# Will this change to a Trainium2 kernel pass its check?

The kernel runs 3 model parts in a row (fastc, vitl, phimoe) on the 8 cores of one Trainium2 chip. It is written with Tile and Bass and kept as a source tree under src/, which a build step joins into one file. The check builds it, runs it in the instruction-level simulator with the race detector on, and compares the outputs with a reference. The source before the change passes.

## The change

~~~diff
--- a/src/fastc/ffn.py
+++ b/src/fastc/ffn.py
@@ -9,11 +9,11 @@
 def up_tiles(m, f, up, tag, hT, banks):
     nc, pe, act, ticks = m.nc, m.pe, m.act, []
     for t in range(16):
-        b = banks.take()
+        b, w, c = banks.take(), up[t * len(up) // 16], t * 128 % (HIDDEN // len(up))
         ps = m.arena.bank(b)[:, 0 : GROUPS * ROWS].rearrange("p (g t) -> p g t", g=GROUPS)
         for i, k in enumerate(in_turn(4)):
             pe.wait(hT[0][k], hT[1][k])
-            last = nc.tensor.matmul(ps, lhsT=up[:, k, t * 128 : (t + 1) * 128], rhs=f.hT[:, :, k, :], start=i == 0, stop=i == 3)
+            last = nc.tensor.matmul(ps, lhsT=w[:, k, c : c + 128], rhs=f.hT[:, :, k, :], start=i == 0, stop=i == 3)
         act.wait(pe.did(last))
         ticks.append(act.did(nc.scalar.activation(out=f.hid[:, :, t, :], in_=ps, func=ACT.Silu, bias=f.cols(f"b_{tag}up", t))))
         banks.give(b, ticks[t])
@@ -45,7 +45,7 @@
             if g in now:
                 join(m, f, done, x, g, made, tail)
         meanwhile.end()
-        done.pe += [up, *down, f.rows, m.const.ident, m.const.pick, f.hid, m.arena.pairs[2]]
+        done.pe += [*up, *down, f.rows, m.const.ident, m.const.pick, f.hid, m.arena.pairs[2]]
         done.act += [columns.cols, f.hid]
         done.dve += [f.x, *s.own(), columns.cols]
         done.pool += [s.rstd, s.mv, m.const.half]
--- a/src/fastc/state.py
+++ b/src/fastc/state.py
@@ -47,11 +47,11 @@
         self.y0 = [at(f"fc_y0{j}", [ROWS, 512], BF16, S + 8192 + 1024 * j) for j in range(2)]
         self.cT = [at(f"fc_cT{j}", [128, 4, 80], BF16, MIX + 2112 + 640 * j) for j in range(2)]
         add = stream.add
-        self.f1up = add("f1up", 0, 0, v("w_f1up"))
+        self.f1up = [add(f"f1up{j}", 0, 4096 * j, v("w_f1up")[:, 512 * j : 512 * j + 512]) for j in range(4)]
         self.f1down = [add(f"f1down{j}", 1, 4096 * j, v("w_f1down")[512 * j : 512 * j + 512, :]) for j in range(4)]
         self.wq, self.wk, self.wv, self.wo = (add("fc_w" + c, 2, 4096 * j, v("w_" + c)) for j, c in enumerate("qkvo"))
         self.pw1, self.pw2 = add("pw1", 3, 0, v("w_pw1")), add("pw2", 3, 8192, v("w_pw2"))
-        self.f2up = add("f2up", 4, 0, v("w_f2up"))
+        self.f2up = [add("f2up", 4, 0, v("w_f2up"))]
         self.f2down = [add("f2down", 5, 0, v("w_f2down"))]
     def cols(self, key, k=0):
         return (self.early if key in KEYS_EARLY else self.late)(key, k)
~~~

## Review

The change splits f1up into four streamed tiles and makes f2up a one-entry list. Where in src/ are f1up, f2up, f1down, f2down and the stream object named, so that each reader and writer of these tiles can be opened?

~~~text
$ grep -rnE 'f1up|f2up|f1down|f2down|stream|Stream' src
src/vitl/state.py:5:from src.common.stream import RING_AT, SLOT
src/vitl/state.py:9:    def __init__(self, m, stream):
src/vitl/state.py:37:        self.raw, self.folded = (stream.place(n, 6, b, k, 384) for n, b, k in (("vl_raw", 0, 8), ("vl_folded", 6144, 4)))
src/vitl/state.py:39:        stream.load("vl_raw", 6, self.raw, [(self.raw[:, :, 128 * j : 128 * j + 128], i["vitl_w_" + k].rearrange("(k p) n -> p k n", p=128))
src/vitl/state.py:41:        self.wo = stream.add("vl_wo", 7, 0, i["vitl_w_o"])
src/vitl/state.py:42:        self.up = [stream.add(f"vl_up{j}", 8 + j, 0, i["vitl_w_up"][:, j * 1024 : (j + 1) * 1024]) for j in range(4)]
src/vitl/state.py:43:        self.down = [stream.add(f"vl_down{j}", 12 + j, 0, i["vitl_w_down"][j * 1024 : (j + 1) * 1024, :]) for j in range(4)]
src/schedule.py:3:from src.common.stream import Stream, hold
src/schedule.py:23:def fastc(m, f, v, h, stream):
src/schedule.py:24:    start(m, f, stream)
src/schedule.py:25:    ffn(m, f, f.xin, "f1", f.f1up, f.f1down, Meanwhile(m, f), then_norm(m, f, EPS), 3)
src/schedule.py:32:    stream.start(4, 5, 6, behind=(f.kT, f.V))
src/schedule.py:37:    stream.start(7, 8, 9, behind=(f.mix_got,))
src/schedule.py:40:        stream.start(10, 11)
src/schedule.py:41:        ffn(m, f, f.x, "f2", f.f2up, f.f2down, Fold(m, v), then_out(m, f), 9, now=(0,))
src/schedule.py:48:def vitl(m, f, v, h, stream, y0_all):
src/schedule.py:50:    stream.start(12, 13, behind=v.c_all)
src/schedule.py:52:    stream.start(14)
src/schedule.py:60:        stream.start(15, behind=(v.mix_got,))
src/schedule.py:63:    stream.start(16, 17)
src/schedule.py:78:    stream = Stream(m)
src/schedule.py:79:    f, v, h = Fastc(m, stream), Vitl(m, stream), Phimoe(m, stream)
src/schedule.py:81:        fastc(m, f, v, h, stream)
src/schedule.py:82:        vitl(m, f, v, h, stream, y0_all)
src/common/stream.py:9:class Stream:
src/common/exchange.py:14:def opened(m, outs, sends, stream=None):
src/common/exchange.py:15:    with m.tc.collective(replica_groups=EVERYONE, shared_outs=outs, sems=sends, stream=stream) as cc:
src/phimoe/state.py:4:from src.common.stream import RING, RING_AT, SLOT
src/phimoe/state.py:7:    def __init__(self, m, stream):
src/phimoe/state.py:41:        self.wq = stream.add("ph_wq", 16, 0, i["phimoe_w_q"])
src/phimoe/state.py:42:        self.wk, self.wv, self.wo = (stream.add("ph_w" + c, 17, b, i["phimoe_w_" + c]) for c, b in (("k", 0), ("v", 4096), ("o", 8192)))
src/fastc/start.py:3:from src.common.stream import hold
src/fastc/start.py:18:def load_rest(m, f, done, stream):
src/fastc/start.py:21:    stream.emit(done, 0, 1)
src/fastc/start.py:28:    stream.emit(done, 2, 3)
src/fastc/start.py:39:def start(m, f, stream):
src/fastc/start.py:48:        load_rest(m, f, done, stream)
src/fastc/state.py:5:KEYS_EARLY = ["g_f1", "b_f1", "b_f1up"]
src/fastc/state.py:6:KEYS = ["g_a", "b_a", "g_c", "b_c", "b_pw1", "g_dw", "b_dw", "g_f2", "b_f2", "b_f2up"]
src/fastc/state.py:7:ROW_KEYS = ["b_f1down", "b_v", "b_o", "b_pw1", "b_pw2", "b_f2down"]
(46 lines in all)
~~~

The grep listed schedule.py lines 25 and 41 as passing f1up and f2up to ffn, and start.py lines 21 and 28 as emitting slots 0 to 3. How does src/common/stream.py place a tile, split the transfer, choose a queue and order slots?

~~~text
$ cat -n src/common/stream.py | sed -n '1,80p'
1	from src.common.engines import section, whole
2	from src.common.names import BF16
3	SLOT = 16384
4	RING = 8
5	RING_AT = 61440
6	def hold(m, tensors):
7	    if tensors:
8	        m.nc.sync.keepalive_nop([m.nc.sync.lower_ap(whole(t)) for t in tensors])
9	class Stream:
10	    def __init__(self, m):
11	        self.m, self.loads = m, {}
12	    def add(self, name, slot, inner, src):
13	        t = self.place(name, slot, inner, src.shape[0] // 128, src.shape[1])
14	        self.load(name, slot, t, [(t[:, :, :], src.rearrange("(k p) n -> p k n", p=128))])
15	        return t
16	    def place(self, name, slot, inner, k, n):
17	        return self.m.arena.at(name, [128, k, n], BF16, RING_AT + (slot % RING) * SLOT + inner)
18	    def load(self, name, slot, tensor, moves):
19	        self.loads.setdefault(slot, []).append((name, tensor, moves))
20	    def start(self, *slots, behind=()):
21	        with section(self.m, "load") as done:
22	            hold(self.m, behind)
23	            self.emit(done, *slots)
24	            next(iter(done.more.values())).extend(behind)
25	    def emit(self, done, *slots):
26	        for s in slots:
27	            for name, tensor, moves in self.loads.pop(s):
28	                sem = self.m.tc.alloc_semaphore("in_" + name)
29	                for out, src in moves:
30	                    self.m.nc.sync.dma_start(out=out, in_=src).then_inc(sem, 16)
31	                done.more[(sem, 16 * len(moves))] = [tensor]
~~~

What does the whole of src/fastc/ffn.py do with up and down, and which engines are waited on at each step?

~~~text
$ cat -n src/fastc/ffn.py | sed -n '1,70p'
1	from src.common.consts import add_row
2	from src.common.engines import Banks, section
3	from src.common.names import ACT, ALU
4	from src.common.norms import Turner, in_turn
5	from src.common.warm import keep_warm
6	from src.fastc.config import GROUPS, HIDDEN, ROWS
7	def add_bias(m, out, rows, r, n):
8	    return m.nc.tensor.matmul(out, lhsT=rows[:, :], rhs=m.const.ident[:, r : r + 1].to_broadcast([128, n]), start=False, stop=True)
9	def up_tiles(m, f, up, tag, hT, banks):
10	    nc, pe, act, ticks = m.nc, m.pe, m.act, []
11	    for t in range(16):
12	        b = banks.take()
13	        ps = m.arena.bank(b)[:, 0 : GROUPS * ROWS].rearrange("p (g t) -> p g t", g=GROUPS)
14	        for i, k in enumerate(in_turn(4)):
15	            pe.wait(hT[0][k], hT[1][k])
16	            last = nc.tensor.matmul(ps, lhsT=up[:, k, t * 128 : (t + 1) * 128], rhs=f.hT[:, :, k, :], start=i == 0, stop=i == 3)
17	        act.wait(pe.did(last))
18	        ticks.append(act.did(nc.scalar.activation(out=f.hid[:, :, t, :], in_=ps, func=ACT.Silu, bias=f.cols(f"b_{tag}up", t))))
19	        banks.give(b, ticks[t])
20	    return ticks
21	def ffn(m, f, x, tag, up, down, meanwhile, tail, warm, now=(0, 1)):
22	    nc, pe, act, s = m.nc, m.pe, m.act, f.norm
23	    rows, columns = 16 // len(down), f.early if tag == "f1" else f.late
24	    row, at = f.row("b_" + tag + "down")
25	    with section(m, "ffn_" + tag) as done:
26	        meanwhile.before()
27	        turner, hT = Turner(m, done, f.hT, ROWS), []
28	        for g in range(GROUPS):
29	            turner.flip(lambda k: s.xn[g][0:ROWS, 128 * k : 128 * k + 128], 4)
30	            done.at(pe.now(), s.xn[g])
31	            keep_warm(m, 3 if g else warm, 3)
32	            hT.append(turner.scaled(f.hT[:, g, :, :], 4, lambda k: f.cols("g_" + tag, k), lambda k: f.cols("b_" + tag, k), alone=g == 0))
33	        meanwhile.emit()
34	        hid = up_tiles(m, f, up, tag, hT, Banks(m, (0, 1, 2, 3)))
35	        meanwhile.later(hid[1])
36	        done.at(pe.now(), f.hT, m.arena.pairs[0], m.arena.pairs[1])
37	        done.at(act.now(), m.arena.pairs[0], m.arena.pairs[1])
38	        for g in range(GROUPS):
39	            ps = m.arena.bank(4 + g)[0:ROWS, :]
40	            add_row(m, ps, row, at, ROWS)
41	            for k in range(16):
42	                pe.wait(hid[k])
43	                last = nc.tensor.matmul(ps, lhsT=f.hid[:, g, k, :], rhs=down[k // rows][:, k % rows, :], start=False, stop=k == 15)
44	            made = pe.did(last)
45	            if g in now:
46	                join(m, f, done, x, g, made, tail)
47	        meanwhile.end()
48	        done.pe += [up, *down, f.rows, m.const.ident, m.const.pick, f.hid, m.arena.pairs[2]]
49	        done.act += [columns.cols, f.hid]
50	        done.dve += [f.x, *s.own(), columns.cols]
51	        done.pool += [s.rstd, s.mv, m.const.half]
52	        meanwhile.last(done)
53	def join(m, f, done, x, g, made, tail):
54	    m.dve.wait(made)
55	    t = m.dve.did(m.nc.vector.scalar_tensor_tensor(f.x[:, g, :], m.arena.bank(4 + g)[0:ROWS, :], 0.5, x[:, g, :], ALU.mult, ALU.add))
56	    done.at(t, m.arena.pairs[2], x.tensor if hasattr(x, "tensor") else x)
57	    tail(done, g, t)
58	def then_norm(m, f, eps):
59	    def tail(done, g, tick):
60	        done.at(f.norm.norm(m, g, f.x[:, g, :], eps, tick), f.norm.xn[g])
61	    return tail
~~~

On which queues, in which order and behind which waits does src/fastc/start.py emit them?

~~~text
$ cat -n src/fastc/start.py | sed -n '1,70p'
1	from src.common.engines import section
2	from src.common.names import ACT, ALU
3	from src.common.stream import hold
4	from src.common.warm import keep_warm
5	from src.fastc.config import EPS, GROUPS, HALO, OWN, ROWS, TAPS
6	def load_first(m, f, done):
7	    nc, x, edge = m.nc, m.ins["fastc_x"], m.tc.alloc_semaphore("in_edges")
8	    in_x = m.tc.alloc_semaphore("in_x")
9	    q, pid, p = nc.sync, m.pid, nc.scalar.partition_id()
10	    for queue, out, first, n in ((q, f.xin[HALO:ROWS, 0, :], pid * OWN, 80), (nc.scalar, f.xin[0:80, 1, :], p * OWN + 80, 80),
11	                                 (q, f.xin[0:HALO, 0, :], ((pid + 7) & 7) * OWN + (OWN - HALO), HALO), (nc.scalar, f.xin[80:ROWS, 1, :], ((p + 1) & 7) * OWN, HALO)):
12	        queue.dma_start(out=out, in_=x[m.ds(first, n), :]).then_inc(in_x, 16)
13	    f.early.load(m, done, nc.scalar)
14	    f.taps.load(m, done, nc.scalar)
15	    table = nc.inline_tensor(m.np.array([[r > 0, r < 7] for r in range(8)], dtype="float32"), name="fc_edges")
16	    q.dma_start(out=f.mask[:, :], in_=table[m.ds(pid, 1), :].to_broadcast([128, 2])).then_inc(edge, 16)
17	    done.more.update({(in_x, 64): [f.xin], (edge, 16): [f.mask]})
18	def load_rest(m, f, done, stream):
19	    q, i = m.nc.sync, m.ins
20	    in_rows, in_angles = (m.tc.alloc_semaphore("in_" + k) for k in ("rows", "angles"))
21	    stream.emit(done, 0, 1)
22	    for k in f.row_at:
23	        m.nc.scalar.dma_start(out=f.row_in(k), in_=i["fastc_" + k][0:512].unsqueeze(0)).then_inc(in_rows, 16)
24	    r = f.late.n - 8
25	    f.late.load(m, done, q, [(f.late.rows[r : r + 8, 64 * c : 64 * c + 64], i["fastc_b_" + k].rearrange("(h e) -> h e", e=64)) for c, k in enumerate("qk")])
26	    for j, k in enumerate(("fastc_cos", "fastc_sin")):
27	        q.dma_start(out=f.angles[:, j, :, :], in_=i[k].rearrange("(g p) n -> p g n", p=80)).then_inc(in_angles, 16)
28	    stream.emit(done, 2, 3)
29	    done.more.update({(in_rows, 16 * len(f.row_at)): [f.rows], (in_angles, 32): [f.angles]})
30	def load_small(m, f, v, h):
31	    with section(m, "load_small") as done:
32	        hold(m, (f.mix_got,))
33	        in_out, q = m.tc.alloc_semaphore("in_out_rows"), m.nc.sync
34	        for k, t in f.bc.items():
35	            q.dma_start(out=t[:, :], in_=m.ins["fastc_" + k].unsqueeze(0).to_broadcast([ROWS, 512])).then_inc(in_out, 16)
36	        done.more[(in_out, 32)] = [*f.bc.values(), f.mix_got]
37	        v.load(m, done)
38	        h.load(m, done)
39	def start(m, f, stream):
40	    nc, pe, act, pool = m.nc, m.pe, m.act, m.pool
41	    with section(m, "zeros") as done:
42	        for t in (f.early.rows[:, :], f.late.rows[:, :], f.rows[:, :, :]):
43	            m.dve.did(nc.vector.memset(t, 0.0))
44	        done.at((m.dve, 1), f.early.rows)
45	        done.dve = [f.rows, f.late.rows]
46	    with section(m, "first_loads") as done:
47	        load_first(m, f, done)
48	        load_rest(m, f, done, stream)
49	    with section(m, "constants") as done:
50	        f.norm.clear(m)
51	        m.const.make(m)
52	        done.pool = [*m.const.all(), f.norm.mv]
53	    with section(m, "first_norm") as done:
54	        keep_warm(m, 11)
55	        pe.did(nc.tensor.matmul(m.arena.bank(0)[:, 0:128], lhsT=m.const.ident[:, :], rhs=m.const.ident[:, :], start=True, stop=True))
56	        act.did(nc.scalar.activation(out=f.rinv[:, 0:1], in_=m.const.half[0:ROWS, 0:1], func=ACT.Silu))
57	        for g, t in enumerate(f.norm.norm_both(m, [lambda g=g: (f.xin[:, g, :], None) for g in range(GROUPS)], EPS)):
58	            done.at(t, f.norm.xn[g])
59	        done.pe = [m.const.ident, m.const.pick, m.arena.pairs[0]]
60	        done.act = [m.const.half, f.rinv]
61	        done.dve = [f.xin, *f.norm.own()]
62	        done.pool = [m.const.half, f.norm.mv, f.norm.rstd]
63	class Meanwhile:
64	    def __init__(self, m, f):
65	        self.m, self.f = m, f
66	    def before(self):
67	        m, f = self.m, self.f
68	        ticks = [c.turn(m, bank, scaled) for c, bank, scaled in ((f.early, 5, ()), (f.taps, 4, (("taps", 0, 36, 0.5),)))]
69	        m.act.wait(ticks[0])
70	        m.dve.wait(ticks[1])
~~~

The grep showed only the key lists of src/fastc/state.py, not its placements. Where does src/fastc/state.py place the fastc tiles, and which ring slot does f1up use?

~~~text
$ cat -n src/fastc/state.py | sed -n '1,70p'
1	from src.common.columns import Columns
2	from src.common.names import BF16, F32
3	from src.common.norms import Norm
4	from src.fastc.config import BCAST, BROW, COLS, DIAG, GROUPS, HALO, HT, MASK, MIX, NORM, OWN, ROWS, S, TAPS, TRIG, WINDOW, X
5	KEYS_EARLY = ["g_f1", "b_f1", "b_f1up"]
6	KEYS = ["g_a", "b_a", "g_c", "b_c", "b_pw1", "g_dw", "b_dw", "g_f2", "b_f2", "b_f2up"]
7	ROW_KEYS = ["b_f1down", "b_v", "b_o", "b_pw1", "b_pw2", "b_f2down"]
8	class Fastc:
9	    def __init__(self, m, stream):
10	        at, i = m.arena.at, m.ins
11	        v = lambda k: i["fastc_" + k]
12	        self.early = Columns(m, "fc_early", [(k, v(k)) for k in KEYS_EARLY], COLS)
13	        self.late = Columns(m, "fc", [(k, v(k)) for k in KEYS], COLS + 384, spare=8)
14	        self.taps = Columns(m, "fc_taps", [("taps", v("taps").rearrange("j f -> (j f)"))], COLS + 1024)
15	        self.rows = at("fc_rows", [128, 2, 512], BF16, BROW)
16	        self.row_at = {k: (32 * (j % 4), j // 4) for j, k in enumerate(ROW_KEYS)}
17	        self.bc = {k: at("fc_bc_" + k, [ROWS, 512], BF16, BCAST + 1024 * j) for j, k in enumerate(["g_out", "b_out"])}
18	        self.x = at("fc_x", [ROWS, GROUPS, 512], F32, X)
19	        self.norm = Norm(m, "fc_n", ROWS, GROUPS, 512, NORM)
20	        self.hT = at("fc_hT", [128, GROUPS, 4, ROWS], BF16, HT)
21	        self.diag = at("fc_diag", [128, 4, TAPS, 128], BF16, DIAG)
22	        self.angles = at("fc_angles", [80, 2, 2, 32], BF16, BCAST + 3072)
23	        self.trig = at("fc_trig", [80, 2, 2, 4, 32], BF16, BCAST + 2048)
24	        self.trigT = at("fc_trigT", [128, 2, OWN], BF16, TRIG)
25	        self.rot = at("fc_rot", [128, 128], BF16, TRIG + 640)
26	        self.mask = at("fc_mask", [128, 2], F32, MASK)
27	        self.xin = at("fc_xin", [ROWS, GROUPS, 512], BF16, S)
28	        self.hid = at("fc_hid", [128, GROUPS, 16, ROWS], BF16, S + 2048)
29	        self.raw = at("fc_raw", [128, 2, 320], BF16, S)
30	        self.straight = at("fc_straight", [128, 2, 2 * OWN], BF16, S + 2560)
31	        self.turned = at("fc_turned", [128, 2, 2 * OWN], BF16, S + 3840)
32	        self.wqk = at("fc_wqk", [128, 4, 8, 2, 64], BF16, S + 8192)
33	        self.qk = at("fc_qk", [128, 8, OWN], BF16, S + 16384)
34	        self.v = [at(f"fc_v{j}", [80, 8, 64], BF16, S + 18944 + 1024 * j) for j in range(2)]
35	        self.qT = at("fc_qT", [128, HALO + 1280 + HALO], BF16, S + 20992)
36	        self.kT = at("fc_kT", [128, 1280], BF16, S + 23584)
37	        self.V = at("fc_V", [128, 10, 66], BF16, S + 26144)
38	        self.rest = at("fc_rest", [128, 2, 128], BF16, S + 27488)
39	        self.PT = [at(f"fc_PT{j}", [128, 10 * WINDOW + 48], BF16, S + 3456 * j) for j in range(2)]
40	        self.part = at("fc_part", [128, 10, 2], F32, S + 28000)
41	        self.top = at("fc_top", [128, 10], BF16, S + 28096)
42	        self.rinv = at("fc_rinv", [ROWS, 4], F32, S + 28128)
43	        self.mix_send = at("fc_mix_send", [ROWS, 8, GROUPS, 64], BF16, MIX)
44	        self.mix_got = at("fc_mix_got", [ROWS, GROUPS, 512], BF16, MIX + 2048)
45	        self.gate = at("fc_gate", [128, 4, WINDOW], F32, S)
46	        self.u = at("fc_u", [128, 4, 224], BF16, S + 2688)
47	        self.y0 = [at(f"fc_y0{j}", [ROWS, 512], BF16, S + 8192 + 1024 * j) for j in range(2)]
48	        self.cT = [at(f"fc_cT{j}", [128, 4, 80], BF16, MIX + 2112 + 640 * j) for j in range(2)]
49	        add = stream.add
50	        self.f1up = add("f1up", 0, 0, v("w_f1up"))
51	        self.f1down = [add(f"f1down{j}", 1, 4096 * j, v("w_f1down")[512 * j : 512 * j + 512, :]) for j in range(4)]
52	        self.wq, self.wk, self.wv, self.wo = (add("fc_w" + c, 2, 4096 * j, v("w_" + c)) for j, c in enumerate("qkvo"))
53	        self.pw1, self.pw2 = add("pw1", 3, 0, v("w_pw1")), add("pw2", 3, 8192, v("w_pw2"))
54	        self.f2up = add("f2up", 4, 0, v("w_f2up"))
55	        self.f2down = [add("f2down", 5, 0, v("w_f2down"))]
56	    def cols(self, key, k=0):
57	        return (self.early if key in KEYS_EARLY else self.late)(key, k)
58	    def qk_bias(self, h):
59	        c = self.late.n - 8 + h
60	        return self.late.cols[:, c : c + 1]
61	    def gate_bias(self, t):
62	        return self.cols("b_pw1", 4 + t)
63	    def row_in(self, key):
64	        p, c = self.row_at[key]
65	        return self.rows[p : p + 1, c, :]
66	    def row(self, key):
67	        p, c = self.row_at[key]
68	        return self.rows[:, c, :], p // 32
~~~

Four files showed: stream.py lines 25 to 31 give each added tile its own semaphore on the sync queue; start.py line 21 emits slots 0 and 1; ffn.py line 48 releases up; state.py places f1up at slot 0. Hazards: index range against HIDDEN, overlap of the four tiles, release for the later slot 8, semaphore supply, and the section's waits. What does src/common/engines.py do with done.pe and done.more?

~~~text
$ cat -n src/common/engines.py | sed -n '1,80p'
1	from contextlib import contextmanager
2	class Line:
3	    def __init__(self, sem, engine):
4	        self.engine, self.sem, self.n, self.seen = engine, sem, 0, {}
5	    def did(self, ins):
6	        ins.then_inc(self.sem, 1)
7	        self.n += 1
8	        return self, self.n
9	    def wait(self, *ticks):
10	        for tick in ticks:
11	            if tick is None:
12	                continue
13	            line, n = tick
14	            if self.seen.get(line, 0) < n:
15	                self.engine.wait_ge(line.sem, n)
16	                self.seen[line] = n
17	    def now(self):
18	        return self, self.n
19	class Done:
20	    def __init__(self):
21	        self.pe, self.act, self.dve, self.pool, self.more = [], [], [], [], {}
22	    def at(self, tick, *tensors):
23	        line, n = tick
24	        self.more.setdefault((line.sem, n), []).extend(tensors)
25	@contextmanager
26	def section(m, name):
27	    lines = {"pe": m.pe, "act": m.act, "dve": m.dve, "pool": m.pool}
28	    for line in lines.values():
29	        line.n, line.seen = 0, {}
30	    done, table = Done(), {}
31	    with m.tc.tile_critical(name=name, done=table):
32	        yield done
33	        for key, line in lines.items():
34	            tensors = getattr(done, key)
35	            assert line.n > 0 or not tensors, (name, key)
36	            if line.n:
37	                table.setdefault((line.sem, line.n), []).extend(whole(t) for t in tensors)
38	        for key, tensors in done.more.items():
39	            table.setdefault(key, []).extend(whole(t) for t in tensors)
40	def whole(t):
41	    return t[(slice(None),) * len(t.shape)]
42	class Banks:
43	    def __init__(self, m, banks):
44	        self.m, self.banks, self.turn, self.free = m, banks, 0, {}
45	    def take(self):
46	        b = self.banks[self.turn % len(self.banks)]
47	        self.turn += 1
48	        self.m.pe.wait(self.free.get(b))
49	        return b
50	    def give(self, b, tick):
51	        self.free[b] = tick
~~~

engines.py lines 26 to 39 pass a table of (semaphore, count) to tile lists into tile_critical; those lines do not show the waits themselves, which the library sets. For the index range: what is HIDDEN, and which lines of src/fastc import or use it?

~~~text
$ grep -rnE 'HIDDEN|^S =|^S,|HT|GROUPS, |ROWS =|COLS|RING_AT|SLOT' src
src/main.py:3:EIGHT, HEADS = ("core_a", "core_b", "hbm"), ("core_a", "core_b")
src/main.py:5:    spec = {"fastc_cos": (EIGHT, None), "fastc_sin": (EIGHT, None), "phimoe_w_o": (None, EIGHT)}
src/main.py:7:        spec.update({"vitl_w_" + k: (None, EIGHT), "vitl_b_" + k: (EIGHT,), "phimoe_w_" + k: (None, HEADS)})
src/vitl/config.py:1:TOKENS, WIDTH, HIDDEN, HEADS = 1024, 1024, 4096, 16
src/vitl/config.py:6:COLS, SMALL = 208896, 209920
src/vitl/config.py:10:XB, B_DOWN, NORM, HT = 31744, 35840, 37888, 40096
src/vitl/state.py:5:from src.common.stream import RING_AT, SLOT
src/vitl/state.py:6:from src.vitl.config import (B_DOWN, B_O, C, C_ALL, COLS, HID, HT, KT, MIX_GOT, MIX_SEND, MIXT, NORM, OWN, PT, QT, SMALL,
src/vitl/state.py:12:        self.cols = Columns(m, "vl", [(k, i["vitl_" + k]) for k in keys], COLS)
src/vitl/state.py:17:        self.top = at("vl_top", [128, 16], BF16, COLS + 608)
src/vitl/state.py:18:        self.rinv = at("vl_rinv", [128, 4], F32, COLS + 640)
src/vitl/state.py:34:        self.hT = at("vl_hT", [128, 8, 128], BF16, HT)
src/vitl/state.py:38:        self.low = at("vl_low", [128, 384], F32, RING_AT + 6 * SLOT + 9216)
src/common/stream.py:3:SLOT = 16384
src/common/stream.py:5:RING_AT = 61440
src/common/stream.py:17:        return self.m.arena.at(name, [128, k, n], BF16, RING_AT + (slot % RING) * SLOT + inner)
src/phimoe/config.py:6:COLS, IDENT32, MASK = 210496, 210944, 211456
src/phimoe/state.py:4:from src.common.stream import RING, RING_AT, SLOT
src/phimoe/state.py:5:from src.phimoe.config import C_ALL, COLS, CT, IDENT32, LAST, MASK, MIX_ALL, MIX_ORD, NORM, OWN, ROWS, SMALL, SMALL_END, Y2, Y2_ALL
src/phimoe/state.py:9:        self.cols = Columns(m, "ph", [(k, i["phimoe_" + k]) for k in ("g_a", "b_a")], COLS, spare=2)
src/phimoe/state.py:14:        fixed = RING_AT + RING * SLOT
src/phimoe/state.py:18:        self.y1_all = at("ph_y1_all", [128, 8, 1024], BF16, RING_AT + 2 * SLOT)
src/fastc/config.py:1:TOKENS, WIDTH, HIDDEN, HEADS = 1280, 512, 2048, 8
src/fastc/config.py:5:OWN_ROWS = (slice(HALO, ROWS), slice(0, ROWS - HALO))
src/fastc/config.py:8:COLS, BROW, BCAST, X, MIX, NORM, HT, DIAG, TRIG, MASK, S = 2048, 4096, 6144, 9856, 13952, 18048, 20224, 21568, 30784, 32704, 32768
src/fastc/start.py:5:from src.fastc.config import EPS, GROUPS, HALO, OWN, ROWS, TAPS
src/fastc/state.py:4:from src.fastc.config import BCAST, BROW, COLS, DIAG, GROUPS, HALO, HT, MASK, MIX, NORM, OWN, ROWS, S, TAPS, TRIG, WINDOW, X
src/fastc/state.py:12:        self.early = Columns(m, "fc_early", [(k, v(k)) for k in KEYS_EARLY], COLS)
src/fastc/state.py:13:        self.late = Columns(m, "fc", [(k, v(k)) for k in KEYS], COLS + 384, spare=8)
src/fastc/state.py:14:        self.taps = Columns(m, "fc_taps", [("taps", v("taps").rearrange("j f -> (j f)"))], COLS + 1024)
src/fastc/state.py:18:        self.x = at("fc_x", [ROWS, GROUPS, 512], F32, X)
src/fastc/state.py:19:        self.norm = Norm(m, "fc_n", ROWS, GROUPS, 512, NORM)
src/fastc/state.py:20:        self.hT = at("fc_hT", [128, GROUPS, 4, ROWS], BF16, HT)
src/fastc/state.py:27:        self.xin = at("fc_xin", [ROWS, GROUPS, 512], BF16, S)
src/fastc/state.py:28:        self.hid = at("fc_hid", [128, GROUPS, 16, ROWS], BF16, S + 2048)
src/fastc/state.py:43:        self.mix_send = at("fc_mix_send", [ROWS, 8, GROUPS, 64], BF16, MIX)
src/fastc/state.py:44:        self.mix_got = at("fc_mix_got", [ROWS, GROUPS, 512], BF16, MIX + 2048)
src/fastc/conv.py:6:from src.fastc.config import EPS, GROUPS, HALO, ROWS, TAPS, WINDOW
src/fastc/ffn.py:6:from src.fastc.config import GROUPS, HIDDEN, ROWS
src/fastc/attend.py:5:from src.fastc.config import GROUPS, HALO, OWN, ROWS, WINDOW
(41 lines in all)
~~~

HIDDEN in src/fastc/config.py line 1 is 2048, so with four tiles t * 4 // 16 selects tile t // 4 and columns run within 512; with one tile the index is 0. That index hazard is closed once the shapes hold. By the placement in stream.py, 2-byte tiles [128, 4, 512] of 4096 bytes fill offsets 61440 to 77824 exactly, without mutual overlap. Which lines of the pages in docs/ speak of done tables and critical sections?

~~~text
$ grep -rnE 'done=|done table|tile_critical' docs
(library or docs, not printed)
~~~

The grep listed several lines between 118 and 160 of docs/trainium-docs/programming-models/02-tile.md, on critical sections. Which accesses does each engine wait for inside such a section, and is there a limit on semaphores?

~~~text
$ cat -n docs/trainium-docs/programming-models/02-tile.md | sed -n '116,172p'
(library or docs, not printed)
~~~

For a section with done=, the Tile page showed that Tile delays a body instruction behind prior work on its tensors, that later code depending on how the body used a listed tile waits for every value the tile is listed under, that alloc_sbuf_tensor_at placements sharing bytes under different names count as aliases, and that a hand-placed tensor missing from the list brings the drains back. The lines showed no limit on semaphores. In what order does src/schedule.py run the sections and start later slots over slot 0?

~~~text
$ cat -n src/schedule.py | sed -n '1,80p'
1	from src.common.exchange import aside, in_written_order, opened
2	from src.common.names import BF16
3	from src.common.stream import Stream, hold
4	from src.fastc import attend as fc_attend
5	from src.fastc.conv import conv
6	from src.fastc.config import EPS
7	from src.fastc.ffn import ffn, then_norm
8	from src.fastc.final import second_group, then_out, to_next, to_rows, turn_out
9	from src.fastc.qkv import queries_keys, to_heads, values, values_to_heads
10	from src.fastc.start import Meanwhile, load_small, start
11	from src.fastc.state import Fastc
12	from src.phimoe import attend as ph_attend
13	from src.phimoe.leave import leave, mix_to_all, y2_to_all
14	from src.phimoe.prepare import prepare
15	from src.phimoe.qkv import last_rows
16	from src.phimoe.qkv import to_rows as y1_to_rows
17	from src.phimoe.state import Phimoe
18	from src.vitl import attend as vl_attend
19	from src.vitl.enter import enter
20	from src.vitl.fold import Fold, fold_bias_now
21	from src.vitl.mlp import mlp, project
22	from src.vitl.state import Vitl
23	def fastc(m, f, v, h, stream):
24	    start(m, f, stream)
25	    ffn(m, f, f.xin, "f1", f.f1up, f.f1down, Meanwhile(m, f), then_norm(m, f, EPS), 3)
26	    with opened(m, [f.qT[0:64, :], f.kT[0:64, :]], 2) as cc:
27	        queries_keys(m, f)
28	        cc.send(*to_heads(f))
29	    with opened(m, [f.V[:, :, 0:64]], 3, "values") as cc:
30	        values(m, f)
31	        cc.send(*values_to_heads(f))
32	    stream.start(4, 5, 6, behind=(f.kT, f.V))
33	    with opened(m, [f.mix_got[:, :, :]], 1) as cc:
34	        fc_attend.attend(m, f)
35	        cc.send(fc_attend.to_owners(f))
36	    load_small(m, f, v, h)
37	    stream.start(7, 8, 9, behind=(f.mix_got,))
38	    with opened(m, [c[:, :, :, :] for c in v.c_all], 2) as cc:
39	        conv(m, f)
40	        stream.start(10, 11)
41	        ffn(m, f, f.x, "f2", f.f2up, f.f2down, Fold(m, v), then_out(m, f), 9, now=(0,))
42	        turn_out(m, f, 0)
43	        cc.send(to_next(f, v, 0))
44	        second_group(m, f)
45	        fold_bias_now(m, v)
46	        turn_out(m, f, 1)
47	        cc.send(to_next(f, v, 1))
48	def vitl(m, f, v, h, stream, y0_all):
49	    enter(m, v)
50	    stream.start(12, 13, behind=v.c_all)
51	    aside(m, (), *to_rows(f, y0_all))
52	    stream.start(14)
53	    v.load_late(m, y0_all)
54	    with opened(m, [v.mix_got[:, :, :]], 1) as cc:
55	        vl_attend.attend(m, v)
56	        cc.send(vl_attend.to_owners(v))
57	    m.nc.sync.dma_start(out=m.outs[0][:, :], in_=y0_all[:, :])
58	    project(m, v)
59	    with opened(m, [h.c_all[:, :, :]], 1) as cc:
60	        stream.start(15, behind=(v.mix_got,))
61	        mlp(m, v, h)
62	        cc.send(last_rows(h))
63	    stream.start(16, 17)
64	def phimoe(m, v, h):
65	    prepare(m, h)
66	    aside(m, (h.c_all,), y1_to_rows(v, h))
67	    with opened(m, [h.mix_all[:, :, :]], 1) as cc:
68	        ph_attend.attend(m, h)
69	        cc.send(mix_to_all(h))
70	    hold(m, (h.mix_all,))
71	    m.nc.sync.dma_start(out=m.outs[1][:, :].rearrange("(r p) f -> p r f", p=128), in_=h.y1_all[:, :, :])
72	    with opened(m, [h.y2_all[h.norm.p, :]], 1) as cc:
73	        leave(m, h)
74	        cc.send(y2_to_all(h))
75	    m.nc.sync.dma_start(out=m.outs[2][:, :], in_=h.y2_all[h.norm.p, :])
76	def run(m):
77	    y0_all = m.nc.dram_tensor("y0_all", [1280, 512], BF16)
78	    stream = Stream(m)
79	    f, v, h = Fastc(m, stream), Vitl(m, stream), Phimoe(m, stream)
80	    with in_written_order(m):
~~~

schedule.py lines 24, 25, 37 showed f1up read at line 25 and slot 8, which shares slot 0 modulo 8, started at line 37. The open hazard is the supply of semaphores, since three more are allocated. What do the docs say of the number of semaphores a kernel may allocate?

~~~text
$ grep -rnE '[0-9]+ (hardware )?semaphores|out of semaphores|semaphore(s)? (limit|pool|budget|are left|left)|at most [0-9]+ (semaphore|DMA)|number of semaphores' docs
(library or docs, not printed)
~~~

The docs give 256 hardware semaphores per core at docs/SKILL.md line 55 and 00-overview.md line 102. Which lines of src/ allocate a semaphore or pass a count of sems?

~~~text
$ grep -rnE 'alloc_semaphore|Columns\(|opened\(|aside\(|sems=|\bemit\(|up_tiles|\.hid\b' src
src/vitl/mlp.py:56:            hid.append(act.did(nc.scalar.activation(out=v.hid[:, t, :], in_=ps, func=ACT.Silu, scale=SLOPE, bias=v.cols("b_up", t))))
src/vitl/mlp.py:62:                last = nc.tensor.matmul(ps, lhsT=v.hid[:, t, :], rhs=v.down[t // 8][:, t % 8, cols], start=t == 0, stop=t == 31)
src/vitl/mlp.py:70:        done.pe = [v.up[3], *v.down, v.hT, v.hid, *s.xn, m.const.ident, *m.arena.pairs]
src/vitl/mlp.py:71:        done.act = [v.hid, v.rinv, m.const.half, v.cols.cols, h.cT, m.arena.pairs[0], m.arena.pairs[1], m.arena.pairs[3]]
src/vitl/state.py:12:        self.cols = Columns(m, "vl", [(k, i["vitl_" + k]) for k in keys], COLS)
src/vitl/state.py:35:        self.hid = at("vl_hid", [128, 32, 128], BF16, HID)
src/vitl/state.py:46:        in_bv = m.tc.alloc_semaphore("in_vl_bv")
src/vitl/state.py:50:        q, i, in_b, in_xr = m.nc.sync, m.ins, m.tc.alloc_semaphore("in_vl_b"), m.tc.alloc_semaphore("in_xr")
src/vitl/fold.py:8:    def emit(self):
src/vitl/enter.py:16:    def emit(ps, first, cores, skip, to):
src/vitl/enter.py:29:    emit([m.arena.bank(part)[:, 0:480], m.arena.bank(2 + part)[:, 0:480]], 2, 6, 0, lambda t: blocks(t, part))
src/vitl/enter.py:31:        emit([m.arena.bank(4)[:, 0:64], m.arena.bank(5)[:, 0:64]], 1, 1, 16, lambda t: t[:, 0:64].rearrange("p (r t) -> p r t", r=1))
src/schedule.py:26:    with opened(m, [f.qT[0:64, :], f.kT[0:64, :]], 2) as cc:
src/schedule.py:29:    with opened(m, [f.V[:, :, 0:64]], 3, "values") as cc:
src/schedule.py:33:    with opened(m, [f.mix_got[:, :, :]], 1) as cc:
src/schedule.py:38:    with opened(m, [c[:, :, :, :] for c in v.c_all], 2) as cc:
src/schedule.py:51:    aside(m, (), *to_rows(f, y0_all))
src/schedule.py:54:    with opened(m, [v.mix_got[:, :, :]], 1) as cc:
src/schedule.py:59:    with opened(m, [h.c_all[:, :, :]], 1) as cc:
src/schedule.py:66:    aside(m, (h.c_all,), y1_to_rows(v, h))
src/schedule.py:67:    with opened(m, [h.mix_all[:, :, :]], 1) as cc:
src/schedule.py:72:    with opened(m, [h.y2_all[h.norm.p, :]], 1) as cc:
src/common/stream.py:23:            self.emit(done, *slots)
src/common/stream.py:25:    def emit(self, done, *slots):
src/common/stream.py:28:                sem = self.m.tc.alloc_semaphore("in_" + name)
src/common/machine.py:16:            Line(self.tc.alloc_semaphore("did_" + n), e) for n, e in (("pe", self.nc.tensor), ("act", self.nc.scalar), ("dve", self.nc.vector), ("pool", self.nc.gpsimd)))
src/common/columns.py:15:        sem = m.tc.alloc_semaphore("in_" + self.name)
src/common/exchange.py:14:def opened(m, outs, sends, stream=None):
src/common/exchange.py:15:    with m.tc.collective(replica_groups=EVERYONE, shared_outs=outs, sems=sends, stream=stream) as cc:
src/common/exchange.py:17:def aside(m, behind, *moves):
src/common/exchange.py:18:    with opened(m, [out for out, *_ in moves], len(moves), "aside") as cc:
src/phimoe/state.py:9:        self.cols = Columns(m, "ph", [(k, i["phimoe_" + k]) for k in ("g_a", "b_a")], COLS, spare=2)
src/phimoe/state.py:52:            sem = m.tc.alloc_semaphore("in_" + k)
src/fastc/start.py:7:    nc, x, edge = m.nc, m.ins["fastc_x"], m.tc.alloc_semaphore("in_edges")
src/fastc/start.py:8:    in_x = m.tc.alloc_semaphore("in_x")
src/fastc/start.py:20:    in_rows, in_angles = (m.tc.alloc_semaphore("in_" + k) for k in ("rows", "angles"))
src/fastc/start.py:21:    stream.emit(done, 0, 1)
src/fastc/start.py:28:    stream.emit(done, 2, 3)
src/fastc/start.py:33:        in_out, q = m.tc.alloc_semaphore("in_out_rows"), m.nc.sync
src/fastc/start.py:71:    def emit(self):
(51 lines in all)
~~~

The lines list one semaphore per added tile, so the change adds three to that list. Bytes, indexes, release and queue order are closed on lines that were read; the supply of semaphores is open, with three more than before. Does the changed kernel pass the check?

## Verdict

1. The change loads f1up as four tiles [128, 4, 512] on sync, each with its own semaphore (stream.py 25 to 31); f2up becomes a one-entry list.
2. Index: HIDDEN is 2048. With four tiles, t * 4 // 16 picks tile t // 4, and c is t * 128 modulo 512; the column sum is t * 128. With one tile, index 0 and c = t * 128.
3. Bytes: offsets 0, 4096, 8192, 12288 in slot 0 end at 16384, where slot 1 begins. The four tiles share no bytes, so none is an alias of another.
4. Read after load: one in_f1up wait before; now Tile adds a wait per tile for the matmuls, since each tile is listed under (sem, 16).
5. Overwrite: slot 8 lies on slot 0 modulo 8 and starts at schedule.py 37. ffn.py 48 lists *up under the last PE count, so vl_up0 waits for every tile as an alias.
6. Order: the sync transfers of slots 0 and 1 follow those of load_first, precede the other sync transfers of load_rest and depend on nothing in ffn_f1, so a PE wait between banks closes no cycle.
7. Open: three more semaphores; how many of the 256 a kernel may take was not read. Exhaustion is likely not reached. This weighs most; passes is the likelier outcome.

Forecast: passes.

## The check

~~~text
tile_stack_fastc_vitl_phimoe.py: 35 modules, 1508 lines
Relative error of output 0 in the simulator: 3.694e-03
Relative error of output 1 in the simulator: 4.542e-03
Relative error of output 2 in the simulator: 5.460e-03
1 passed
~~~

## What the pass rests on

The run passed, with relative errors of 3.694e-03, 4.542e-03 and 5.460e-03. The safety rests most on each f1up tile being listed under the count of its own load semaphore. Which lines of the simulator tell whether a read of a tile whose load is unfinished ends as a RaceCondition or as an uninitialized read?

~~~text
$ grep -rnE 'RaceCondition|uninitialized|potentially conflicting' lib/concourse/bass_interp.py
(library or docs, not printed)
~~~

The grep in bass_interp.py listed no line that tells which kind comes first. What do the docs pages say of how the race detector treats a DMA in flight and of the uninitialized read check?

~~~text
$ grep -rnE '[Rr]ace detector|RaceCondition|uninitialized|race_detect' docs
(library or docs, not printed)
~~~

Which error comes first for a DMA in flight stays open. The weightiest guard is the count in stream.py line 31, which ties each tile to its own semaphore. Does the kernel fail when f1up1, f1up2 and f1up3 are listed under the semaphore of f1up0?

Line 31 of src/common/stream.py lists each f1up tile as finished at the count of its own load semaphore, from which Tile derives the wait of PE before the matmuls on that tile. With all four tiles listed under in_f1up0 at 16, and the other three semaphores listed with no tile, PE waits for the first load alone. The matmuls of t = 4 onward on f1up1 to f1up3 then have no order against their own loads on the sync queue, and should race with those writes.

~~~diff
--- a/src/common/stream.py
+++ b/src/common/stream.py
@@ -28,5 +28,9 @@
                 sem = self.m.tc.alloc_semaphore("in_" + name)
                 for out, src in moves:
                     self.m.nc.sync.dma_start(out=out, in_=src).then_inc(sem, 16)
-                done.more[(sem, 16 * len(moves))] = [tensor]
+                key = (sem, 16 * len(moves))
+                done.more[key] = []
+                if name == "f1up0":
+                    self.first = key
+                done.more[self.first if name.startswith("f1up") else key].append(tensor)
 
~~~

Data race: the build should succeed, and the race detector should raise a RaceCondition between a PE matmul reading one of f1up1 to f1up3 and the sync DMA that writes it, likely f1up1 first.

~~~text
tile_stack_fastc_vitl_phimoe.py: 35 modules, 1512 lines
E   concourse.bass_interp.WorkerRaceCondition: Worker process crashed during simulation: 1 (exit code 1), 2 (exit code 1), 3 (exit code 1), 4 (exit code 1), 5 (exit code 1), 6 (exit code 1), 7 (exit code 1), 8 (exit code 1)
E   Worker 1 raised bass_rust.RaceCondition: Single-core race (core 0)
E   READ(timed_kernel/f1up1_151) without proper synchronization with prior op WRITE(timed_kernel/f1up1_151) that updates in_f1up1 to 16, but this READ only waited on in_f1up1 >= 0. The prior op is SDMA packets on HWDGE queue of SP (qSPDynamicHW) engines 0,1,2,3,4,5,6,7,8,9,10,11,12,13,14,15 (#4 on engine 0).
E   Prior Instruction I-269 :  SP DMACopy out=[dt.bfloat16@timed_kernel/f1up1_151_set:[[2048, 128], [512, 4], [1, 512]]] in=[dt.bfloat16@fastc_w_f1up_set+512:[[2048, 128], [262144, 4], [1, 512]]] queue=qSPDynamicHW mode=Copy oob_is_err=True cce_op=AluOpType.bypass single_packet=False ant_dge_precooked=True  update:S[in_f1up1]+=16 layer=timed_kernel
E   Current Instruction I-492 :  PE Matmult wait:S[did_act]>=8 out=[dt.float32@banks01_set:[[1024, 128], [1, 168]]] in=[dt.bfloat16@timed_kernel/fc_hT_117_set+168:[[672, 128], [336, 2], [1, 84]], dt.bfloat16@timed_kernel/f1up1_151_set+1024:[[2048, 128], [1, 128]]] start_tensor_calc=True stop_tensor_calc=False tile_size=(128, 128) tile_position=(0, 0)  layer=timed_kernel
E   Prior WRITE AP: PhysicalAccessPattern(ap=[[2048, 128], [512, 4], [1, 512]], offset=0, dtype=dt.bfloat16, dynamic_ap_info=None, memref='timed_kernel/f1up1_151', memsetref='timed_kernel/f1up1_151_set', shape_register=None, bass_ap=None)
E   Current READ AP: PhysicalAccessPattern(ap=[[2048, 128], [1, 128]], offset=1024, dtype=dt.bfloat16, dynamic_ap_info=None, memref='timed_kernel/f1up1_151', memsetref='timed_kernel/f1up1_151_set', shape_register=None, bass_ap=None)
E   Shadow view of prior WRITE:24
E   Shadow view of current READ:147
E   Prior Instruction Traceback:
E     File "test_sim_stack_fastc_vitl_phimoe.py", line 1161, in test_tile_stack_fastc_vitl_phimoe
E       _rtest()
E     File "test_sim_stack_fastc_vitl_phimoe.py", line 867, in test_tile_stack_fastc_vitl_phimoe
E       _ret = tile_stack_fastc_vitl_phimoe_kernel(tc, ins, outs)
E     File "src/main.py:12, in tile_stack_fastc_vitl_phimoe_kernel
E       schedule__run(common_machine__Machine(tc, ins, outs))
E     File "src/schedule.py:81, in schedule__run
E       schedule__fastc(m, f, v, h, stream)
E     File "src/schedule.py:24, in schedule__fastc
E       fastc_start__start(m, f, stream)
E     File "src/fastc/start.py:48, in fastc_start__start
E       fastc_start__load_rest(m, f, done, stream)
E     File "src/fastc/start.py:21, in fastc_start__load_rest
E       stream.emit(done, 0, 1)
E     File "src/common/stream.py:30, in emit
E       self.m.nc.sync.dma_start(out=out, in_=src).then_inc(sem, 16)
E   Current Instruction Traceback:
E     File "test_sim_stack_fastc_vitl_phimoe.py", line 1161, in test_tile_stack_fastc_vitl_phimoe
E       _rtest()
E     File "test_sim_stack_fastc_vitl_phimoe.py", line 867, in test_tile_stack_fastc_vitl_phimoe
E       _ret = tile_stack_fastc_vitl_phimoe_kernel(tc, ins, outs)
E     File "src/main.py:12, in tile_stack_fastc_vitl_phimoe_kernel
E       schedule__run(common_machine__Machine(tc, ins, outs))
E     File "src/schedule.py:81, in schedule__run
E       schedule__fastc(m, f, v, h, stream)
E     File "src/schedule.py:25, in schedule__fastc
E       fastc_ffn__ffn(m, f, f.xin, "f1", f.f1up, f.f1down, fastc_start__Meanwhile(m, f), fastc_ffn__then_norm(m, f, fastc_config__EPS), 3)
E     File "src/fastc/ffn.py:34, in fastc_ffn__ffn
E       hid = fastc_ffn__up_tiles(m, f, up, tag, hT, common_engines__Banks(m, (0, 1, 2, 3)))
E     File "src/fastc/ffn.py:16, in fastc_ffn__up_tiles
E       last = nc.tensor.matmul(ps, lhsT=w[:, k, c : c + 128], rhs=f.hT[:, :, k, :], start=i == 0, stop=i == 3)
E   caused by RuntimeError: in instruction I-492: OpDebugInfo(OpDebugInfoData { op_name: None, tensorizer_id: None, filename: Some("tile_stack_fastc_vitl_phimoe.py"), lineno: Some(408), bass_funcname: Some("fastc_ffn__up_tiles"), kernel_name: Some("test_tile_stack_fastc_vitl_phimoe:timed_kernel"), 
E   (The other workers' errors are in this exception's `raised`, and on stderr.)
1 failed
~~~

## Why

In src/common/stream.py, line 28 gives each of f1up0 to f1up3 its own semaphore, and line 31 lists each tile in done.more under that semaphore at 16. The changed kernel passed with this listing. With f1up1 to f1up3 listed under in_f1up0 instead, worker 1 raised a RaceCondition: the PE matmul at src/fastc/ffn.py line 16 read f1up1 having waited only on in_f1up1 >= 0, while the load on qSPDynamicHW updates in_f1up1 to 16. That message names f1up1 alone, so it does not isolate f1up2 or f1up3. No run took *up out of ffn.py line 48, so the release is not isolated either.

In these runs, the up-projection matmuls held where each weight tile was listed under the full count of its own load's semaphore, and raced where f1up1 was listed under another load's.

Read before the verdict: src/common/stream.py:1-80, src/fastc/ffn.py:1-70, src/fastc/start.py:1-70, src/fastc/state.py:1-70, src/common/engines.py:1-80, docs/trainium-docs/programming-models/02-tile.md:116-172, src/schedule.py:1-80.
